# Will this change to a Trainium2 kernel pass its check?

The kernel runs 3 model parts in a row (qformer, siglip, santa) on the 8 cores of one Trainium2 chip. It is written with Tile and Bass and kept as a source tree under src/, which a build step joins into one file. The check builds it, runs it in the instruction-level simulator with the race detector on, and compares the outputs with a reference. The source before the change passes.

## The change

~~~diff
--- a/src/common/matmul.py
+++ b/src/common/matmul.py
@@ -15,13 +15,13 @@
         rows = slice(base, base + in_.shape[0])
         ins = s.kit.pe.transpose(out, in_, s.kit.consts.eye[rows, rows])
     return s.mark("pe", ins)
-def columns(s, bank, pieces, out, engine="dve"):
+def columns(s, bank, pieces, out):
     kit = s.kit
     for col, first, row in pieces:
         spot = kit.f32(bank)[first : first + row.shape[1], col : col + 1]
         ins = kit.pe.matmul(spot, row, kit.consts.ones[:, 0:1], start=True, stop=True)
     made = s.mark("pe", ins)
-    return copy(s, engine, out[:, :], kit.f32(bank)[:, : out.shape[1]], [made])
+    return lambda engine: copy(s, engine, out[:, :], kit.f32(bank)[:, : out.shape[1]], [made])
 def add_col(s, engine, out, in_, col, after=(), scale=None):
     if engine == "act":
         return s.op("act", after, s.kit.act.activation, out, in_, ACT.Identity, bias=col)
--- a/src/qformer/layer.py
+++ b/src/qformer/layer.py
@@ -8,15 +8,16 @@
 def self_attention(kit, plan, wires):
     consts = kit.consts
     with section(kit, "self_attention") as s:
-        warm(s, 7, 7)
+        warm(s, 10, 7)
+        turned = selfattn.turn(s, plan)
         biased = scalars.self_attention(s, plan, 6)
         for engine in ("act", "dve"):
             s.wait(engine, biased)
-        warm(s, 2, 7)
-        turned = selfattn.turn(s, plan)
+        warm(s, 1, 7)
         scores, v_0, v_1 = selfattn.project(s, plan, turned)
         columns = scalars.first_close(s, plan, 2)
         exps, v_1 = selfattn.soften(s, plan, scores, v_1)
+        columns = columns()
         marks, turned, mixed = selfattn.mix(s, plan, exps, (v_0, v_1))
         s.banks([columns], 2)
         s.banks(turned, 4, 0, 5, 3, 7)
--- a/src/qformer/scalars.py
+++ b/src/qformer/scalars.py
@@ -9,16 +9,19 @@
 def norm(gain, bias):
     return [(i * c.TILES + k, 0, row[:, k :: c.TILES]) for i, row in enumerate((gain, bias)) for k in range(c.TILES)]
 def self_attention(s, plan, bank):
-    done = columns(s, bank, heads(plan.b_q, plan.b_k, plan.b_v), plan.cols_self)
+    done = columns(s, bank, heads(plan.b_q, plan.b_k, plan.b_v), plan.cols_self)("dve")
     s.keep([done], plan.b_q, plan.b_k, plan.b_v)
     return done
 def first_close(s, plan, bank):
     rows = plan.b_ck, plan.b_cq, plan.b_cv
-    done = columns(s, bank, [*norm(plan.g_a, plan.b_a), *heads(*rows, at=12)], plan.cols_a, "act")
-    s.keep([done], plan.g_a, plan.b_a, *rows, plan.cols_a)
-    return done
+    evacuate = columns(s, bank, [*norm(plan.g_a, plan.b_a), *heads(*rows, at=12)], plan.cols_a)
+    def finish():
+        done = evacuate("act")
+        s.keep([done], plan.g_a, plan.b_a, *rows, plan.cols_a)
+        return done
+    return finish
 def second_close(s, plan, bank):
-    done = columns(s, bank, norm(plan.g_c, plan.b_c), plan.cols_c, "act")
+    done = columns(s, bank, norm(plan.g_c, plan.b_c), plan.cols_c)("act")
     s.keep([done], plan.g_c, plan.b_c, plan.cols_c)
     return done
 
~~~

## Review

Nothing has been printed yet beyond the diff, which moves the call of selfattn.turn ahead of scalars.self_attention and defers the copy of first_close in src/qformer/layer.py. Starting from that hunk, which other calls of the section surround the moved ones, and which banks and marks do they name?

~~~text
$ cat -n src/qformer/layer.py | sed -n '1,60p'
1	from src.common.exchange import gather, scatter
2	from src.common.matmul import pace, preload, touch, warm
3	from src.common.order import section
4	from src.qformer import close, cross, fold, mlp, scalars, selfattn, source
5	from src.siglip import config as after
6	ROWS = "R p n -> S p R n"
7	FIRST = (6, 1)
8	def self_attention(kit, plan, wires):
9	    consts = kit.consts
10	    with section(kit, "self_attention") as s:
11	        warm(s, 7, 7)
12	        biased = scalars.self_attention(s, plan, 6)
13	        for engine in ("act", "dve"):
14	            s.wait(engine, biased)
15	        warm(s, 2, 7)
16	        turned = selfattn.turn(s, plan)
17	        scores, v_0, v_1 = selfattn.project(s, plan, turned)
18	        columns = scalars.first_close(s, plan, 2)
19	        exps, v_1 = selfattn.soften(s, plan, scores, v_1)
20	        marks, turned, mixed = selfattn.mix(s, plan, exps, (v_0, v_1))
21	        s.banks([columns], 2)
22	        s.banks(turned, 4, 0, 5, 3, 7)
23	        s.keep(mixed, plan.mix1)
24	        s.banks([mixed[0]], 6)
25	        s.banks([mixed[1]], 1)
26	        s.keep([marks[2]], plan.xs, plan.x, plan.xqT, plan.xsT, plan.w_q, plan.w_k, plan.w_v)
27	        s.keep([marks[2]], plan.q_a, plan.q_b, plan.k_a, plan.k_b)
28	        s.keep([marks[2]], plan.v, plan.p, plan.pT)
29	        s.rest(plan.cols_self, *plan.soft.tensors, consts.eye, consts.ones)
30	    wires.post("mix1", [gather(plan.all1[:, :, :], plan.mix1[:, :], ROWS)])
31	def source_rows(kit, plan, stream):
32	    with section(kit, "source_rows") as s:
33	        tiles = (0, 2, "act"), (1, 3, "dve"), (2, 4, "act"), (3, 0, "dve")
34	        out = [source.turn(s, plan, m, bank, engine) for m, bank, engine in tiles]
35	        out += [source.turn_rest(s, plan, m, bank, "dve") for m, bank in ((0, 7), (2, 5))]
36	        started = close.residual(s, FIRST, plan.b_o, plan.x)
37	        s.wait("pe", out[1])
38	        touched = touch(s, 3, plan.w_o[:, 5, 0:384])
39	        source.pair_weights(s, plan, 0, plan.w_ck)
40	        gate = s.gate(out[0])
41	        for mark, bank in zip((*out, touched), (2, 3, 4, 0, 7, 5, 3)):
42	            s.banks([mark], bank)
43	        s.banks([started], *FIRST)
44	        s.keep([started], plan.x, plan.b_o, kit.consts.eye, kit.consts.ones)
45	        s.rest(plan.mem, plan.memT, plan.w_ck, plan.w_2, plan.w_o, kit.consts.zeros)
46	    stream.batch("w_cq", gate)
47	THIRD = range(0, 4), range(4, 9), range(9, 11)
48	THIRD_BANK = 7
49	def first_close(kit, plan, wires, stream):
50	    with section(kit, "first_close") as s:
51	        picked = close.pick(s, plan, plan.all1)
52	        projected = close.project(s, plan, FIRST, plan.mixT, plan.w_o, picked)
53	        keys = []
54	        def fill():
55	            paired = source.pair_weights(s, plan, 1, plan.w_cv)
56	            keys.append(source.keys(s, plan, 2))
57	            source.third_head(s, plan, THIRD_BANK, THIRD[0], [paired])
58	        normed = close.norm(s, plan, FIRST, (0, 3), projected, plan.x1T, plan.cols_a, fill)
59	        gate = s.gate(*keys)
60	        third = source.third_head(s, plan, THIRD_BANK, THIRD[1])
~~~

Lines 11 to 29 of src/qformer/layer.py show the order turn, project, first_close, soften, mix, with columns in bank 2 and biased in bank 6. From the calls to selfattn at lines 16 to 20, which banks, engines and waits do turn, project, soften and mix use, and does any of them touch bank 2 or bank 6?

~~~text
$ cat -n src/qformer/selfattn.py | sed -n '1,75p'
1	from concourse.bass import ds
2	from src.common.matmul import add_col, chain, copy, flips
3	from src.common.softmax import expo, inverse, peak, share
4	from src.qformer import config as c
5	K = c.TILES
6	A, B = slice(0, 128), slice(128, 192)
7	LOW = slice(0, 64)
8	def turn(s, plan):
9	    marks = []
10	    for bank in (0, 1):
11	        tiles = s.kit.bf16(bank)[:, : 3 * 256]
12	        spots = tiles.rearrange("p (k i n) -> p k i n", k=3, i=2)
13	        flipped = flips(s, [(spots[:, k, i, :], plan.xs[:, i, 3 * bank + k :: K]) for k in range(3) for i in range(2)])
14	        out = plan.xsT[:, 3 * bank : 3 * bank + 3, :].rearrange("p k n -> p (k n)")
15	        marks.append(copy(s, "dve", out, tiles, [flipped]))
16	    return marks
17	def pick(s, plan, turned):
18	    half = s.kit.half["dve"]
19	    xq = copy(s, "dve", plan.xqT[:, :, :], plan.xsT[:, :, ds(half * c.HALF, c.HALF)], turned)
20	    return xq, copy(s, "dve", plan.x[:, :], plan.xs[:, ds(half, 1), :].squeeze(1))
21	def project(s, plan, turned):
22	    kit = s.kit
23	    q, k_a, k_b = kit.f32(2), kit.f32(3)[:, 0:256], kit.f32(4)[LOW, 0:256]
24	    def columns(out, w, cols, x, **more):
25	        return chain(s, out, [(w[:, t, cols], x[:, t, :]) for t in range(K)], **more)
26	    k_a_done = columns(k_a, plan.w_k, A, plan.xsT, each=[turned[0]] * 3 + [turned[1]] * 3)
27	    k_b_done = columns(k_b, plan.w_k, B, plan.xsT)
28	    xq, _ = pick(s, plan, turned)
29	    columns(q[:, 0:128], plan.w_q, A, plan.xqT, after=[xq])
30	    q_done = columns(q[LOW, 128:256], plan.w_q, B, plan.xqT)
31	    k_a_out = add_col(s, "act", plan.k_a[:, :], k_a, plan.cols_self[:, 2:3], [k_a_done])
32	    k_b_out = add_col(s, "act", plan.k_b[:, :], k_b, plan.cols_self[LOW, 3:4], [k_b_done])
33	    add_col(s, "dve", plan.q_a[:, :], q[:, 0:128], plan.cols_self[:, 0:1], [q_done], scale=c.SCALE)
34	    q_out = add_col(s, "dve", plan.q_b[:, :], q[LOW, 128:256], plan.cols_self[LOW, 1:2], scale=c.SCALE)
35	    v = []
36	    for i in range(2):
37	        out = kit.f32(i)[:, 0:192]
38	        done = chain(s, out, [(plan.xsT[:, t, i * 128 : (i + 1) * 128], plan.w_v[:, t, :]) for t in range(K)])
39	        v.append((out, done))
40	        if i == 0:
41	            scores = score(s, plan, q_out, k_a_out, k_b_out)
42	    v_0 = copy(s, "dve", plan.v[:, 0, :], v[0][0], [v[0][1]])
43	    return scores, v_0, v[1]
44	def score(s, plan, q, k_a, k_b):
45	    out = [s.kit.f32(bank)[:, 0:256] for bank in (5, 6, 7)]
46	    parts = (slice(0, 64), slice(64, 128))
47	    marks = [chain(s, out[h], [(plan.q_a[at, :], plan.k_a[at, :])], [q, k_a]) for h, at in enumerate(parts)]
48	    marks.append(chain(s, out[2], [(plan.q_b[:, :], plan.k_b[:, :])], [k_b]))
49	    return [*zip(out, marks)]
50	def soften(s, plan, scores, v_1):
51	    soft, p = plan.soft, plan.p
52	    tops = [peak(s, soft, slice(h, h + 1), scores[h][0], [scores[h][1]]) for h in range(3)]
53	    exps = [expo(s, soft, h, p[:, h, :], scores[h][0], [tops[h]]) for h in range(3)]
54	    v_out = copy(s, "act", plan.v[:, 1, :], v_1[0], [v_1[1]])
55	    return exps, v_out
56	def mix(s, plan, exps, v_marks):
57	    kit, soft, p = s.kit, plan.soft, plan.p
58	    banks, engines, turned = (4, 0, 5), ("dve", "dve", "act"), []
59	    for h in range(3):
60	        done = inverse(s, soft, slice(h, h + 1), [exps[h]])
61	        shared = share(s, "dve", soft, h, p[:, h, :], [done])
62	        tiles = kit.bf16(banks[h])[:, 0:256]
63	        moves = [(tiles[:, kt * 128 : (kt + 1) * 128], p[:, h, kt * 128 : (kt + 1) * 128]) for kt in range(2)]
64	        flipped = flips(s, moves, [shared])
65	        turned.append((engines[h], plan.pT[:, 2 * h : 2 * h + 2, :].rearrange("p k n -> p (k n)"), tiles, [flipped]))
66	        if h:
67	            turned[h - 1] = copy(s, *turned[h - 1])
68	    turned[2] = copy(s, *turned[2])
69	    marks = [mix_head(s, MIX, plan.v, plan.pT, 2, h, [turned[h], *v_marks]) for h in range(3)]
70	    return marks, turned, finish_mix(s, MIX, marks, plan.cols_self[:, 4:6], plan.mix1)
71	MIX = (6, 1)
72	def mix_head(s, banks, v, p_turned, tiles, h, after):
73	    low, high = slice(0, 64), slice(64, 128)
74	    first, second = s.kit.f32(banks[0]), s.kit.f32(banks[1])
75	    whole = [(first[(low, high)[h], 0:128], slice(0, 128))] if h < 2 else [(second[low, 0:64], low), (second[high, 0:64], high)]
~~~

src/qformer/selfattn.py shows turn in banks 0 and 1, project using bank 2 for q at line 23, and scores in banks 5, 6, 7 at line 45; so bank 2 and bank 6 are both shared. Hazards: the bank 6 score against the bias read, the bank 2 columns against q reads and later users, inputs not yet loaded for the earlier turn, and mark counts. How do mark, wait, keep and op in the section behave?

~~~text
$ cat -n src/common/order.py | sed -n '1,80p'
1	from contextlib import contextmanager
2	ENGINES = ("pe", "act", "dve", "pool")
3	RING = 8
4	VECTORS = 3
5	class Lines:
6	    def __init__(self, tc):
7	        names = [*ENGINES, *(f"load{k}" for k in range(RING)), *(f"vec{k}" for k in range(VECTORS))]
8	        self.semaphores = {name: tc.alloc_semaphore(name) for name in names}
9	        self.gate, self.opened = tc.alloc_semaphore("gate"), 0
10	def whole(tensor):
11	    return tensor[tuple(slice(None) for _ in tensor.shape)]
12	class Section:
13	    def __init__(self, kit, lines, done):
14	        self.kit, self.lines, self.done = kit, lines, done
15	        self.count, self.reached, self.first, self.fixed = {}, {}, None, {}
16	        self.engines = {"pe": kit.pe, "act": kit.act, "dve": kit.dve, "pool": kit.pool, "sp": kit.sp}
17	    def mark(self, line, ins, by=1):
18	        ins.then_inc(self.lines[line], by)
19	        self.count[line] = self.count.get(line, 0) + by
20	        self.first = self.first or (line, self.count[line])
21	        return line, self.count[line]
22	    def wait(self, engine, *marks):
23	        for mark in marks:
24	            line, n = mark
25	            if self.reached.get((engine, line), 0) < n:
26	                self.engines[engine].wait_ge(self.lines[line], n)
27	                self.reached[engine, line] = n
28	    def op(self, engine, after, call, *args, **kwargs):
29	        self.wait(engine, *after)
30	        return self.mark(engine, call(*args, **kwargs))
31	    def gate(self, *marks):
32	        self.wait("pool", *marks)
33	        lines = self.kit.lines
34	        self.kit.pool.nop().then_inc(lines.gate, 1)
35	        lines.opened += 1
36	        return lines.opened
37	    def keep(self, marks, *tensors):
38	        for t in tensors:
39	            if id(t) in self.kit.fixed:
40	                self.fixed[id(t)] = t
41	        for line, n in marks:
42	            more = [whole(t) for t in tensors if id(t) not in self.fixed]
43	            self.done.setdefault((self.lines[line], n), []).extend(more)
44	    def rest(self, *tensors):
45	        self.keep([*self.count.items()], *tensors)
46	    def banks(self, marks, *numbers):
47	        self.keep(marks, *(self.kit.arena.banks[k] for k in numbers))
48	@contextmanager
49	def section(kit, name):
50	    done = {}
51	    with kit.tc.tile_critical(name=name, done=done):
52	        s = Section(kit, kit.lines.semaphores, done)
53	        yield s
54	        s.rest()
55	        if s.fixed:
56	            line, n = s.first
57	            done.setdefault((s.lines[line], n), []).extend(whole(t) for t in s.fixed.values())
~~~

The lines of src/qformer/selfattn.py also show that line 2 imports add_col, chain, copy and flips from src/common/matmul.py, one of the files that the diff changes. How do copy, flips, columns, chain and warm issue their waits and marks, and on which engines?

~~~text
$ cat -n src/common/matmul.py | sed -n '1,75p'
1	from concourse import mybir
2	ALU = mybir.AluOpType
3	ACT = mybir.ActivationFunctionType
4	def chain(s, out, pairs, after=(), start=True, stop=True, each=None):
5	    s.wait("pe", *after)
6	    last = len(pairs) - 1
7	    for i, (lhs_t, rhs) in enumerate(pairs):
8	        if each:
9	            s.wait("pe", each[i])
10	        ins = s.kit.pe.matmul(out, lhs_t, rhs, start=start and i == 0, stop=stop and i == last)
11	    return s.mark("pe", ins)
12	def flips(s, moves, after=(), base=0):
13	    s.wait("pe", *after)
14	    for out, in_ in moves:
15	        rows = slice(base, base + in_.shape[0])
16	        ins = s.kit.pe.transpose(out, in_, s.kit.consts.eye[rows, rows])
17	    return s.mark("pe", ins)
18	def columns(s, bank, pieces, out, engine="dve"):
19	    kit = s.kit
20	    for col, first, row in pieces:
21	        spot = kit.f32(bank)[first : first + row.shape[1], col : col + 1]
22	        ins = kit.pe.matmul(spot, row, kit.consts.ones[:, 0:1], start=True, stop=True)
23	    made = s.mark("pe", ins)
24	    return copy(s, engine, out[:, :], kit.f32(bank)[:, : out.shape[1]], [made])
25	def add_col(s, engine, out, in_, col, after=(), scale=None):
26	    if engine == "act":
27	        return s.op("act", after, s.kit.act.activation, out, in_, ACT.Identity, bias=col)
28	    call = s.engines[engine].tensor_scalar
29	    if scale is None:
30	        return s.op(engine, after, call, out, in_, col, None, ALU.add)
31	    return s.op(engine, after, call, out, in_, col, scale, ALU.add, ALU.mult)
32	def preload(s, func, after=()):
33	    consts = s.kit.consts
34	    mark = s.op("act", after, s.kit.act.activation, consts.spill[:, :], consts.zeros[:, 0:1], func)
35	    s.keep([mark], consts.spill)
36	    if s.kit.fixed:
37	        s.keep([mark], consts.zeros)
38	    return mark
39	def warm(s, n, bank):
40	    zeros = s.kit.consts.zeros
41	    for _ in range(n):
42	        ins = s.kit.pe.matmul(s.kit.f32(bank), zeros[:, :128], zeros[:, :], start=True, stop=True)
43	    mark = s.mark("pe", ins)
44	    s.keep([mark], zeros)
45	    return mark
46	def touch(s, bank, weights):
47	    zeros, n = s.kit.consts.zeros, weights.shape[1]
48	    return chain(s, s.kit.f32(bank)[:, :n], [(zeros[:, :128], weights)])
49	PAUSE = 400
50	def pace(s, rounds, bank):
51	    kit, zeros = s.kit, s.kit.consts.zeros
52	    if s.count.get("pe"):
53	        s.wait("pe", ("pe", s.count["pe"]))
54	    kit.pe.nop(cycle_cnt=1)
55	    for k in range(rounds):
56	        ins = kit.pe.matmul(kit.f32(bank), zeros[:, :128], zeros[:, :], start=True, stop=True)
57	        if k < rounds - 1:
58	            kit.pe.nop(cycle_cnt=PAUSE)
59	    paced = s.mark("pe", ins)
60	    s.banks([paced], bank)
61	    s.keep([paced], zeros)
62	    return paced
63	def affine_col(s, engine, out, in_, gain, bias, after=()):
64	    if engine == "act":
65	        return s.op("act", after, s.kit.act.activation, out, in_, ACT.Identity, bias=bias, scale=gain)
66	    return s.op(engine, after, s.engines[engine].tensor_scalar, out, in_, gain, bias, ALU.mult, ALU.add)
67	def copy(s, engine, out, in_, after=(), scale=None):
68	    if scale is not None and engine != "act":
69	        return s.op(engine, after, s.engines[engine].tensor_scalar, out, in_, scale, None, ALU.mult)
70	    if engine == "act":
71	        return s.op("act", after, s.kit.act.activation, out, in_, ACT.Copy, scale=1.0 if scale is None else scale)
72	    return s.op(engine, after, s.engines[engine].tensor_copy, out, in_)
~~~

src/common/order.py lines 17 to 30 number each mark when it is emitted, and lines 42 and 43 list tensors in done under their mark; copy at line 72 waits before it issues. Open: bank 2 and bank 6 against other users, and readiness of xs and eye for the earlier turn. Where are plan.xs, plan.cols_a, cols_self and consts.eye used?

~~~text
$ grep -rnE '\b(xs|b_q|b_cq|g_a|b_a|cols_a|cols_self|eye|fixed)\b' src
src/schedule.py:86:    kit.fixed = {id(t) for t in kit.consts.read_only}
src/common/kit.py:17:        self.fixed = set()
src/common/order.py:15:        self.count, self.reached, self.first, self.fixed = {}, {}, None, {}
src/common/order.py:39:            if id(t) in self.kit.fixed:
src/common/order.py:40:                self.fixed[id(t)] = t
src/common/order.py:42:            more = [whole(t) for t in tensors if id(t) not in self.fixed]
src/common/order.py:55:        if s.fixed:
src/common/order.py:57:            done.setdefault((s.lines[line], n), []).extend(whole(t) for t in s.fixed.values())
src/common/rows.py:11:def add(s, banks, eye, x, after=(), cols=None):
src/common/rows.py:13:        mark = chain(s, region(s.kit, bank), [(eye[:, :], x[:, at])], after, start=False, stop=False)
src/common/consts.py:10:                "eye": square,
src/common/consts.py:22:        self.eye, self.eye4, self.ones, self.ones4, self.fold, self.power, *rest = at.values()
src/common/consts.py:24:        self.read_only = (self.eye, self.eye4, self.ones, self.ones4, self.fold, self.power, self.zeros)
src/common/consts.py:25:        self.close = (self.ones, self.eye, self.power)
src/common/consts.py:44:        eye = s.op("dve", [diagonal], dve.tensor_copy, self.eye[:, :], eye32)
src/common/consts.py:50:        s.keep([eye], self.eye)
src/common/matmul.py:16:        ins = s.kit.pe.transpose(out, in_, s.kit.consts.eye[rows, rows])
src/common/matmul.py:36:    if s.kit.fixed:
src/qformer/selfattn.py:13:        flipped = flips(s, [(spots[:, k, i, :], plan.xs[:, i, 3 * bank + k :: K]) for k in range(3) for i in range(2)])
src/qformer/selfattn.py:20:    return xq, copy(s, "dve", plan.x[:, :], plan.xs[:, ds(half, 1), :].squeeze(1))
src/qformer/selfattn.py:31:    k_a_out = add_col(s, "act", plan.k_a[:, :], k_a, plan.cols_self[:, 2:3], [k_a_done])
src/qformer/selfattn.py:32:    k_b_out = add_col(s, "act", plan.k_b[:, :], k_b, plan.cols_self[LOW, 3:4], [k_b_done])
src/qformer/selfattn.py:33:    add_col(s, "dve", plan.q_a[:, :], q[:, 0:128], plan.cols_self[:, 0:1], [q_done], scale=c.SCALE)
src/qformer/selfattn.py:34:    q_out = add_col(s, "dve", plan.q_b[:, :], q[LOW, 128:256], plan.cols_self[LOW, 1:2], scale=c.SCALE)
src/qformer/selfattn.py:70:    return marks, turned, finish_mix(s, MIX, marks, plan.cols_self[:, 4:6], plan.mix1)
src/qformer/cross.py:11:    a = add_col(s, "dve", plan.cq_a[:, :], out[:, 0:128], plan.cols_a[:, 14:15], [done], scale=c.SCALE)
src/qformer/cross.py:12:    return a, add_col(s, "dve", plan.cq_b[:, :], out[LOW, 128:256], plan.cols_a[LOW, 15:16], scale=c.SCALE)
src/qformer/layer.py:26:        s.keep([marks[2]], plan.xs, plan.x, plan.xqT, plan.xsT, plan.w_q, plan.w_k, plan.w_v)
src/qformer/layer.py:29:        s.rest(plan.cols_self, *plan.soft.tensors, consts.eye, consts.ones)
src/qformer/layer.py:44:        s.keep([started], plan.x, plan.b_o, kit.consts.eye, kit.consts.ones)
src/qformer/layer.py:58:        normed = close.norm(s, plan, FIRST, (0, 3), projected, plan.x1T, plan.cols_a, fill)
src/qformer/layer.py:70:        s.rest(plan.cols_a, *plan.stats.tensors, kit.consts.eye, kit.consts.power)
src/qformer/layer.py:97:        s.rest(plan.x1T, plan.w_cq, plan.cols_a, plan.ck_a, plan.v_2, plan.w_cv, plan.w_2, plan.memT, kit.consts.eye)
src/qformer/layer.py:121:        mixed = selfattn.finish_mix(s, CROSS_MIX, marks, plan.cols_a[:, 16:18], plan.mix2)
src/qformer/layer.py:131:        s.rest(plan.cp, plan.cols_a)
src/qformer/layer.py:132:        s.rest(*plan.soft.tensors, kit.consts.eye, kit.consts.ones)
src/qformer/layer.py:163:        s.rest(pack.cols, plan.cols_c, *plan.stats.tensors, consts.eye, consts.power, consts.eye4, consts.ones, consts.ones4)
src/qformer/layer.py:181:        s.rest(consts.fold, consts.eye, consts.power)
src/qformer/source.py:17:    return add_col(s, "act", plan.ck_a[:, 0, :], out, plan.cols_a[:, 12:13], [done])
src/qformer/source.py:25:    k_out = add_col(s, "act", plan.ck_b[:, 0, :], out[LOW, :], plan.cols_a[LOW, 13:14], [done])
(68 lines in all)
~~~

MIX at line 71 of src/qformer/selfattn.py names banks 6 and 1, and mix takes banks 4, 0 and 5 at line 58, while finish_mix at line 70 is still unread. Does any line of mix_head or finish_mix use bank 2, and what must the ACT engine wait for there, now that the copy of columns stands ahead of it?

~~~text
$ cat -n src/qformer/selfattn.py | sed -n '69,110p'
69	    marks = [mix_head(s, MIX, plan.v, plan.pT, 2, h, [turned[h], *v_marks]) for h in range(3)]
70	    return marks, turned, finish_mix(s, MIX, marks, plan.cols_self[:, 4:6], plan.mix1)
71	MIX = (6, 1)
72	def mix_head(s, banks, v, p_turned, tiles, h, after):
73	    low, high = slice(0, 64), slice(64, 128)
74	    first, second = s.kit.f32(banks[0]), s.kit.f32(banks[1])
75	    whole = [(first[(low, high)[h], 0:128], slice(0, 128))] if h < 2 else [(second[low, 0:64], low), (second[high, 0:64], high)]
76	    s.wait("pe", *after)
77	    for spot, positions in whole:
78	        done = chain(s, spot, [(v[:, t, h * 64 : (h + 1) * 64], p_turned[:, tiles * h + t, positions]) for t in range(tiles)])
79	    return done
80	def finish_mix(s, banks, marks, bias, out):
81	    first, second = s.kit.f32(banks[0])[:, 0:128], s.kit.f32(banks[1])[:, 0:64]
82	    return (
83	        add_col(s, "dve", out[:, 0:128], first, bias[:, 0:1], [marks[1]]),
84	        add_col(s, "act", out[:, 128:192], second, bias[:, 1:2], [marks[2]]),
85	    )
~~~

mix_head and finish_mix (src/qformer/selfattn.py lines 72 to 85) do not name bank 2: with MIX, mix_head writes banks 6 and 1 and finish_mix reads them, and line 84 puts an ACT read of bank 1 after marks[2]. The former grep stopped at 40 of 68 lines. Where are plan.xs and plan.b_q declared?

~~~text
$ grep -rnE '(^|[^.a-z_])(cols_self|cols_a|xs|b_q|b_ck|g_a)\b|plan\.(xs|b_q|g_a|b_ck)\b.*(load|dma|batch)|(load|dma|batch|vec).*plan\.|tile_critical|allocate\(' src
src/common/order.py:51:    with kit.tc.tile_critical(name=name, done=done):
src/qformer/layer.py:188:    kit.sp.dma_start(rows, plan.all_y0[:, :, :])
src/qformer/plan.py:12:                "xs": bf(128, 2, c.DIM),
src/qformer/plan.py:94:        items = {name: row(c.COLS) for name in ("b_q", "b_k", "b_v", "b_cq", "b_ck", "b_cv")}
src/qformer/plan.py:95:        items |= {name: row(c.DIM) for name in ("b_o", "b_co", "b_down", "g_a", "b_a", "g_c", "b_c")}
src/qformer/loads.py:6:    return rows("b_k", "b_q", "b_v"), rows("b_ck", "g_a", "b_a", "b_cq", "b_cv", "b_o")
src/santa/layer.py:53:    kit.sp.dma_start(kit.outs[2][:, :].rearrange("p (R n) -> p R n", R=8), plan.all_y2[:, :, :])
src/santa/loads.py:15:    for i, name in enumerate(("g_a", "b_a")):
src/santa/loads.py:19:    for name, at in (("b_q", 0), ("b_k", c.COLS), ("b_v", c.COLS + c.THIN)):
src/siglip/config.py:16:    "b_q": 2,
src/siglip/layer.py:88:    kit.sp.dma_start(kit.outs[1][:, :], plan.all_y1[:, :, :, :].rearrange("t R r n -> (t R r) n"))
src/siglip/attention.py:23:        q_out = add_col(s, "dve", plan.q[:, h, :], at, pack.col("b_q", h, DIMS), [q_done], c.SCALE)
src/siglip/loads.py:21:    for name in ("b_q", "b_k"):
src/siglip/loads.py:23:    for i, name in enumerate(("g_a", "b_a")):
~~~

src/common/order.py line 51 wraps the section in tile_critical with the done map; how the section then waits for loads, and how cols_a and bank 2 are released, is open. From that call, where does the library name tile_critical?

~~~text
$ grep -rnE 'tile_critical|\bdone\b' lib/concourse
(library or docs, not printed)
~~~

The src grep placed xs at line 12 and the bias rows at lines 94 and 95 of src/qformer/plan.py; the library grep pointed to the tile_critical entry at lines 849 to 854 of lib/concourse/tile_rust.pyi. What does its description say of waits on earlier writers at a first use, and of releases by done?

~~~text
$ cat -n lib/concourse/tile_rust.pyi | sed -n '845,924p'
(library or docs, not printed)
~~~

Where does src/qformer/plan.py place xs and xsT, and are cols_a and the rows placed there?

~~~text
$ cat -n src/qformer/plan.py | sed -n '1,80p'
1	from src.common.arena import BF16, F32
2	from src.common.norm import Stats
3	from src.common.softmax import Soft
4	from src.qformer import config as c
5	class Plan:
6	    def __init__(self, kit):
7	        bf = lambda *shape: (list(shape), BF16)
8	        lay = kit.line_up
9	        for name, tensor in lay(
10	            "act",
11	            {
12	                "xs": bf(128, 2, c.DIM),
13	                "x": bf(128, c.DIM),
14	                "xqT": bf(128, c.TILES, c.HALF),
15	                "w_q": bf(128, c.TILES, c.COLS),
16	                "w_k": bf(128, c.TILES, c.COLS),
17	                "w_v": bf(128, c.TILES, c.COLS),
18	                "xsT": bf(128, c.TILES, c.POSITIONS),
19	                "q_a": bf(128, c.HALF),
20	                "q_b": bf(64, c.HALF),
21	                "k_a": bf(128, c.POSITIONS),
22	                "k_b": bf(64, c.POSITIONS),
23	                "v": bf(128, 2, c.COLS),
24	                "p": bf(128, c.HEADS, c.POSITIONS),
25	                "pT": bf(128, c.HEADS * 2, c.HALF),
26	            },
27	        ).items():
28	            setattr(self, name, tensor)
29	        wide = {"cp": bf(128, c.HEADS, c.SOURCE), "cpT": bf(128, c.HEADS * 8, c.HALF)}
30	        self.cp, self.cpT = lay("act", wide, at=3 * c.DIM * 2).values()
31	        self.mem = kit.place("mem", "a0", 0, [128, 4, c.SOURCE_DIM])
32	        after = {"memT": bf(128, c.SOURCE_TILES, c.OWN), "w_2": bf(128, c.SOURCE_TILES, 128), "v_2": bf(128, c.OWN)}
33	        self.memT, self.w_2, self.v_2 = lay("a1", after).values()
34	        self.w_ck, self.w_cv, self.w_o, self.w_co = lay(
35	            "a2",
36	            {
37	                "w_ck": bf(128, c.SOURCE_TILES, c.COLS),
38	                "w_cv": bf(128, c.SOURCE_TILES, c.COLS),
39	                "w_o": bf(128, c.TILES, c.DIM),
40	                "w_co": bf(128, c.TILES, c.DIM),
41	            },
42	        ).values()
43	        self.w_up, self.w_down = lay("a3", {"w_up": bf(128, c.TILES, c.HIDDEN), "w_down": bf(128, c.TILES, c.DIM)}).values()
44	        self.ck_a, self.ck_b, self.cv = lay(
45	            "kv", {"ck_a": bf(128, 2, c.OWN), "ck_b": bf(64, 2, c.OWN), "cv": bf(128, 8, c.COLS)}
46	        ).values()
47	        self.w_cq, self.mixT, self.xn, self.x1T, self.x2T, self.hid, self.cq_a, self.cq_b = lay(
48	            "row",
49	            {
50	                "w_cq": bf(128, c.TILES, c.COLS),
51	                "mixT": bf(128, c.TILES, c.HALF),
52	                "xn": bf(128, c.DIM),
53	                "x1T": bf(128, c.TILES, c.HALF),
54	                "x2T": bf(128, c.TILES, c.HALF),
55	                "hid": bf(128, c.TILES, c.HALF),
56	                "cq_a": bf(128, c.HALF),
57	                "cq_b": bf(64, c.HALF),
58	            },
59	        ).values()
60	        self.rows, self.wide = lay("act", {"rows0": ([32, c.DIM], F32), "wide0": bf(32, c.NEXT)}, at=12288).values()
61	        self.wire(kit)
62	        self.vectors(kit)
63	    def wire(self, kit):
64	        bf = lambda *shape: (list(shape), BF16)
65	        placed = kit.line_up(
66	            "wire",
67	            {
68	                "mix1": bf(128, c.COLS),
69	                "all1": bf(128, 8, c.COLS),
70	                "mix2": bf(128, c.COLS),
71	                "all2": bf(128, 8, c.COLS),
72	                "part": bf(128, c.DIM),
73	                "parts": bf(128, c.DIM),
74	                "xn0T": bf(128, 32 * c.NEXT // 128),
75	                "all_xn0T": bf(128, 8, 32 * c.NEXT // 128),
76	                "y0": bf(32, c.DIM),
77	                "all_y0": bf(128, 2, c.DIM),
78	            },
79	        )
80	        for name, tensor in placed.items():
~~~

Lines 12 to 25 of src/qformer/plan.py lay xs to pT in one region named act; cols_a and the rows are not placed there, and the stub in lib at lines 849 to 855 gives the signature of tile_critical but no wait rule. From the call of vectors at line 62 and items at line 94: where are cols_a, cols_self, the rows and soft placed?

~~~text
$ cat -n src/qformer/plan.py | sed -n '80,135p'
80	        for name, tensor in placed.items():
81	            setattr(self, name, tensor)
82	    def posts(self):
83	        return {
84	            "keys a": [self.ck_a[:, 1, :]],
85	            "keys b": [self.ck_b[:, 1, :]],
86	            "values": [self.cv[:, 4:8, :]],
87	            "mix1": [self.all1[:, :, :]],
88	            "mix2": [self.all2[:, :, :]],
89	            "parts": [self.parts[:, :]],
90	            "xn0": [self.all_xn0T[:, :, :]],
91	        }
92	    def vectors(self, kit):
93	        row = lambda n: ([1, n], BF16)
94	        items = {name: row(c.COLS) for name in ("b_q", "b_k", "b_v", "b_cq", "b_ck", "b_cv")}
95	        items |= {name: row(c.DIM) for name in ("b_o", "b_co", "b_down", "g_a", "b_a", "g_c", "b_c")}
96	        items |= {f"cols_{name}": ([128, n], F32) for name, n in (("self", 6), ("a", 18), ("c", 12))}
97	        items |= dict.fromkeys(("g_m", "b_m"), ([32, c.DIM], BF16))
98	        at = 0
99	        for name, tensor in kit.line_up("vec", items, at).items():
100	            setattr(self, name, tensor)
101	        at = 6 * 384 + 7 * 2 * c.DIM + 3 * 32 + 2 * 64 + 2 * 2 * c.DIM
102	        self.soft = Soft(kit, "qs", "vec", at, 128, 12)
103	        self.stats = Stats(kit, "qn", "vec", at + Soft.size(12), 128, 3)
104	        self.end = at + Soft.size(12) + Stats.size(3)
~~~

The stub at lines 849 to 855 of lib/concourse/tile_rust.pyi did not show how a critical section waits for the loads of xs and b_q, nor what a done entry releases. From that call in src/common/order.py line 51, what do the pages say of the waits in a tile_critical body and of done?

~~~text
$ grep -rnE 'tile_critical|`?done=|critical (body|section)' docs
(library or docs, not printed)
~~~

Lines 94 to 104 of src/qformer/plan.py line the rows and cols_a up in the region vec, with soft at a separate offset whose sum was not worked out. The docs grep pointed to lines 118 to 160 of docs/trainium-docs/programming-models/02-tile.md: a raw body in which Tile puts no wait of its own from one instruction to another, tiles finished when their listed counts are reached. Entry waits under done were not read and stay open. How does the changed kernel come out?

## Verdict

1. The change puts selfattn.turn ahead of the bias columns, and delays the ACT copy of bank 2 into cols_a until after soften.
2. Counts: Section.mark (order.py 17-21) numbers marks as emitted, so the DVE marks become turn 1 and 2, bias copy 3. The DVE wait for 3 (layer.py 13-14) also covers turned for pick; chain still makes PE wait for turned (selfattn.py 26).
3. Bank 6: the bias copy reads it on DVE; score (45-48) overwrites it after PE waits for q_out, a later DVE mark. Banks 0 and 1: PE waited for turned before the v chains.
4. Bank 2: PE writes columns after q_out was waited for, so the q reads are over. The delayed copy waits for made; mix and mix_head (56-79) write banks 4, 0, 5, 6 and 1, and finish_mix (80-85) reads 6 and 1, so bank 2 survives. Its release at layer.py 21 uses the new mark.
5. The old ACT wait for made covered v_1; now v_out waits for v_1[1] itself (54), and expo waits for tops.
6. The PE wait for turned[2] in mix_head (69, 76) names an ACT mark after that of the columns copy and so covers the copy; the copy waits for made, which PE marks earlier, so no cycle appears.
7. Open: entry waits for xs and eye under done, the overlap sum of soft with cols_a, and other callers of columns outside src/qformer/scalars.py. The moved accesses are the same ones as before, so these likely hold. The heaviest risk, bank 2, is closed by step 4.

Forecast: passes.

## The check

~~~text
tile_stack_qformer_siglip_santa.py: 40 modules, 1858 lines
Relative error of output 0 in the simulator: 4.841e-03
Relative error of output 1 in the simulator: 5.892e-03
Relative error of output 2 in the simulator: 6.663e-03
1 passed
~~~

## What the pass rests on

The check passed, with relative errors of 4.841e-03, 5.892e-03 and 6.663e-03. Before the change, the ACT wait for made came ahead of soften and also covered the v_1 chain, emitted earlier on PE. Now line 54 of src/qformer/selfattn.py must wait for v_1[1] by itself. Does the check report a race on bank 1 when that argument is taken away?

The wait for v_1[1] at line 54 of src/qformer/selfattn.py orders the ACT read of bank 1 after the second v chain on PE. Before the change the earlier ACT wait for made, a later PE mark, covered it; the delayed copy no longer does. Before line 54 ACT otherwise waits for biased, k_a_done, k_b_done and tops, and the score chains behind tops are emitted before the v_1 chain (lines 36 to 42). Without it, nothing read orders the PE write of bank 1 with the ACT read, so a data race should follow.

~~~diff
--- a/src/qformer/selfattn.py
+++ b/src/qformer/selfattn.py
@@ -51,7 +51,7 @@
     soft, p = plan.soft, plan.p
     tops = [peak(s, soft, slice(h, h + 1), scores[h][0], [scores[h][1]]) for h in range(3)]
     exps = [expo(s, soft, h, p[:, h, :], scores[h][0], [tops[h]]) for h in range(3)]
-    v_out = copy(s, "act", plan.v[:, 1, :], v_1[0], [v_1[1]])
+    v_out = copy(s, "act", plan.v[:, 1, :], v_1[0])
     return exps, v_out
 def mix(s, plan, exps, v_marks):
     kit, soft, p = s.kit, plan.soft, plan.p
~~~

The two accesses should be the PE matmul of the second v chain on PSUM bank 1 and the ACT copy at line 54 of src/qformer/selfattn.py.

~~~text
tile_stack_qformer_siglip_santa.py: 40 modules, 1858 lines
E   concourse.bass_interp.WorkerRaceCondition: Worker process crashed during simulation: 1 (exit code 1), 2 (exit code 1), 3 (exit code 1), 4 (exit code 1), 5 (exit code 1), 6 (exit code 1), 7 (exit code 1), 8 (exit code 1)
E   Worker 1 raised bass_rust.PsumBankConflict: PSUM bank conflict (core 0): Activation READ(bank1) and the earlier PE WRITE(bank1) both use PSUM bank 1, partitions 0-31, and nothing orders them: the earlier instruction is PE instruction #71 and engine Activation is only synchronized with PE instructions through #65. Two engines may not access one 2048-byte PSUM bank within the same 32-partition quadrant at the same time, reads included and whether or not their bytes overlap (here partitions 0-127 on PE and 0-127 on Activation): the bank is one single-ported RAM per partition and the hardware does not arbitrate. On trn2 the NEFF runs to completion and NRT reports TRAINIUM_NC_ERROR_TYPE_PSUM_COLLISION (NRT_EXEC_COMPLETED_WITH_ERR, code 1004), a colliding read can return corrupted data and a colliding Activation or DVE write is mostly dropped; measured for every pairing of a PE write, an Activation read or write and a DVE read or write in one block, clean across quadrants and across banks. Order the two with a semaphore wait, or put them on different banks. (neuron-cc's scheduler fence
E   Prior Instruction I-426 :  PE Matmult out=[dt.float32@bank1_set:[[512, 128], [1, 192]]] in=[dt.bfloat16@timed_kernel/w_v_111_set+960:[[1152, 128], [1, 192]], dt.bfloat16@timed_kernel/xsT_112_set+1408:[[1536, 128], [1, 128]]] start_tensor_calc=False stop_tensor_calc=True tile_size=(128, 128) tile_position=(0, 0)  update:S[pe]++1 layer=timed_kernel
E   Current Instruction I-462 : ACT Activation out=[dt.bfloat16@timed_kernel/v_117_set+192:[[384, 128], [1, 192]]] in=[dt.float32@bank1_set:[[512, 128], [1, 192]], 0, 1, 0] func=ActivationFunctionType.Copy  update:S[act]++1 layer=timed_kernel
E   Prior WRITE AP: PhysicalAccessPattern(ap=[[512, 128], [1, 192]], offset=0, dtype=dt.float32, dynamic_ap_info=None, memref='bank1', memsetref='bank1_set', shape_register=None, bass_ap=None)
E   Current READ AP: PhysicalAccessPattern(ap=[[512, 128], [1, 192]], offset=0, dtype=dt.float32, dynamic_ap_info=None, memref='bank1', memsetref='bank1_set', shape_register=None, bass_ap=None)
E   Prior Instruction Traceback:
E     File "test_sim_stack_qformer_siglip_santa.py", line 1161, in test_tile_stack_qformer_siglip_santa
E       _rtest()
E     File "test_sim_stack_qformer_siglip_santa.py", line 867, in test_tile_stack_qformer_siglip_santa
E       _ret = tile_stack_qformer_siglip_santa_kernel(tc, ins, outs)
E     File "src/main.py:6, in tile_stack_qformer_siglip_santa_kernel
E       schedule__run(tc, ins, outs)
E     File "src/schedule.py:39, in schedule__run
E       qformer_layer__self_attention(kit, one, wires)
E     File "src/qformer/layer.py:17, in qformer_layer__self_attention
E       scores, v_0, v_1 = qformer_selfattn__project(s, plan, turned)
E     File "src/qformer/selfattn.py:38, in qformer_selfattn__project
E       done = common_matmul__chain(s, out, [(plan.xsT[:, t, i * 128 : (i + 1) * 128], plan.w_v[:, t, :]) for t in range(qformer_selfattn__K)])
E     File "src/common/matmul.py:10, in common_matmul__chain
E       ins = s.kit.pe.matmul(out, lhs_t, rhs, start=start and i == 0, stop=stop and i == last)
E   Current Instruction Traceback:
E     File "test_sim_stack_qformer_siglip_santa.py", line 1161, in test_tile_stack_qformer_siglip_santa
E       _rtest()
E     File "test_sim_stack_qformer_siglip_santa.py", line 867, in test_tile_stack_qformer_siglip_santa
E       _ret = tile_stack_qformer_siglip_santa_kernel(tc, ins, outs)
E     File "src/main.py:6, in tile_stack_qformer_siglip_santa_kernel
E       schedule__run(tc, ins, outs)
E     File "src/schedule.py:39, in schedule__run
E       qformer_layer__self_attention(kit, one, wires)
E     File "src/qformer/layer.py:19, in qformer_layer__self_attention
E       exps, v_1 = qformer_selfattn__soften(s, plan, scores, v_1)
E     File "src/qformer/selfattn.py:54, in qformer_selfattn__soften
E       v_out = common_matmul__copy(s, "act", plan.v[:, 1, :], v_1[0])
E     File "src/common/matmul.py:71, in common_matmul__copy
E       return s.op("act", after, s.kit.act.activation, out, in_, common_matmul__ACT.Copy, scale=1.0 if scale is None else scale)
E     File "src/common/order.py:30, in op
E       return self.mark(engine, call(*args, **kwargs))
E   (The other workers' errors are in this exception's `raised`, and on stderr.)
1 failed
~~~

## Why

In src/qformer/selfattn.py, the second v chain writes PSUM bank 1 on PE, and ACT copies it into plan.v at line 54. Before the change, ACT had first waited for made, a later mark on semaphore pe; the deferred columns copy puts that wait after soften, leaving the ordering to the wait for v_1[1] at line 54. With that argument taken away, worker 1 raised PsumBankConflict, reported under WorkerRaceCondition, on the two bank 1 accesses: the write was PE #71, and ACT was synchronized with PE only through #65. The runs do not isolate the deferred bank 2 copy or the earlier turn.

In these versions, line 54's read of bank 1 held where ACT had first waited for the v chain's pe mark or a later one, and failed where it had waited for neither.

Read before the verdict: src/qformer/layer.py:1-60, src/qformer/selfattn.py:1-75, src/common/order.py:1-80, src/common/matmul.py:1-75, src/qformer/selfattn.py:69-110, lib/concourse/tile_rust.pyi:845-924, src/qformer/plan.py:1-80, src/qformer/plan.py:80-135.
